# Will this change to a Trainium2 kernel pass its check?

The kernel runs 3 model parts in a row (unet, mamba780, pythia1b) on the 8 cores of one Trainium2 chip. It is written with Tile and Bass and kept as a source tree under src/, which a build step joins into one file. The check builds it, runs it in the instruction-level simulator with the race detector on, and compares the outputs with a reference. The source before the change passes.

## The change

~~~diff
--- a/src/schedule.py
+++ b/src/schedule.py
@@ -71,14 +71,14 @@
     mamba.body(k)
     pythia_load.down(k, ins, 0)
     mamba.share(k)
-    gate(a["ma.pays"])
-    pythia_load.down(k, ins, 1)
     mamba.exchange_rows(k)
     tc.no_sync_barrier()
+    gate(a["ma.parts"])
+    pythia_load.down(k, ins, 1)
+    tc.no_sync_barrier()
+    unet.store(k, outs)
     pythia.enter(k, lambda s, part: busy(k, s, (3, 8)[part]))
     pythia.project(k)
-    tc.no_sync_barrier()
-    unet.store(k, outs)
     pythia.attention(k, lambda s: mamba.finish_rows(k, s))
     mamba.spread(k)
     pythia.outputs(k)
--- a/src/unet/layer.py
+++ b/src/unet/layer.py
@@ -29,5 +29,5 @@
     gather(k.tc, *((a[f"y0.{i}"][:, 0:1280], a[f"un.y0s{i}"][:, :], "R p c -> S p (R c)", None) for i in range(4)))
 def store(k, outs):
     for i in range(4):
-        k.nc.gpsimd.dma_start(out=outs[0][128 * i : 128 * i + 128, :], in_=k.arena[f"y0.{i}"][:, 0:1280])
+        k.nc.sync.dma_start(out=outs[0][128 * i : 128 * i + 128, :], in_=k.arena[f"y0.{i}"][:, 0:1280])
 
~~~

## Review

The diff moves the gate on ma.pays to a gate on ma.parts, puts pythia_load.down part 1 after a barrier, and moves unet.store to the sync queue ahead of pythia.enter. Starting from the hunk in src/schedule.py: what stands around these calls, and what do gate and no_sync_barrier surround there?

~~~text
$ cat -n src/schedule.py | sed -n '1,80p'
1	from src.common import consts
2	from src.common.kit import Kit
3	from src.common.warm import busy, warm
4	from src.mamba import layer as mamba
5	from src.mamba import load as mamba_load
6	from src.mamba import plan as mamba_plan
7	from src.mamba import setup as mamba_setup
8	from src.pythia import layer as pythia
9	from src.pythia import load as pythia_load
10	from src.pythia import plan as pythia_plan
11	from src.pythia import setup as pythia_setup
12	from src.unet import layer as unet
13	from src.unet import load as unet_load
14	from src.unet import plan as unet_plan
15	from src.unet import setup as unet_setup
16	def place(a):
17	    unet_plan.place(a)
18	    mamba_plan.weights(a)
19	    mamba_plan.place(a)
20	    pythia_plan.weights(a)
21	    pythia_plan.place(a)
22	def run(tc, ins, outs):
23	    k = Kit(tc)
24	    a, gate = k.arena, k.stream.after
25	    place(a)
26	    unet_load.first(k, ins)
27	    unet_load.conv(k, ins, "un.w1", "unet_w_c1")
28	    consts.build(k)
29	    unet_setup.pads(k)
30	    pythia_setup.blank(k)
31	    unet_load.vectors(k, ins)
32	    unet_load.columns(k, ins)
33	    mamba_load.vectors(k, ins)
34	    unet.enter(k)
35	    pythia_load.vectors(k, ins)
36	    gate(a["un.H0b1"])
37	    unet_load.conv(k, ins, "un.w2", "unet_w_c2")
38	    unet_load.attention(k, ins)
39	    consts.scan(k)
40	    unet_setup.spread(k, 7, 0, 3)
41	    warm(k, "warm1", 8)
42	    unet.conv1(k)
43	    gate(a["un.H1b1"])
44	    pythia_load.keys(k, ins, 0)
45	    pythia_load.keys(k, ins, 1)
46	    unet_load.output(k, ins)
47	    mamba_load.steps(k, ins)
48	    unet_setup.columns(k)
49	    unet_setup.spread(k, 6, 3, 4)
50	    mamba_setup.vectors(k, 5)
51	    pythia_setup.vectors(k, 4)
52	    warm(k, "warm2", 4)
53	    unet.conv2(k)
54	    pythia_setup.turn_keys(k, 0)
55	    unet_setup.cut(k)
56	    warm(k, "warm3", 2)
57	    gate(a["un.H0b1"])
58	    mamba_load.inputs(k, ins)
59	    mamba_load.outputs(k, ins)
60	    unet.attention(k)
61	    warm(k, "warm4", 4)
62	    unet.finish(k)
63	    pythia_setup.turn_keys(k, 1)
64	    warm(k, "warm5", 4)
65	    gate(a["y0.3"])
66	    pythia_load.attention(k, ins, ("w_q", "w_k", "w_v"))
67	    pythia_load.up(k, ins)
68	    pythia_load.cache(k, ins)
69	    pythia_load.attention(k, ins, ("w_o",))
70	    mamba.enter(k)
71	    mamba.body(k)
72	    pythia_load.down(k, ins, 0)
73	    mamba.share(k)
74	    gate(a["ma.pays"])
75	    pythia_load.down(k, ins, 1)
76	    mamba.exchange_rows(k)
77	    tc.no_sync_barrier()
78	    pythia.enter(k, lambda s, part: busy(k, s, (3, 8)[part]))
79	    pythia.project(k)
80	    tc.no_sync_barrier()
~~~

Lines 71-80 show part 1 of down following gate(a["ma.pays"]) before exchange_rows, and line 24 binds gate to k.stream.after on the Kit from src.common. The path src/common/stream.py is likely its home. What does after do with its tile, on which queue do the loads go, and what makes them wait?

~~~text
$ cat -n src/common/stream.py | sed -n '1,60p'
1	from src.common.order import views
2	RING = 8
3	class Stream:
4	    def __init__(self, tc):
5	        self.tc, self.nc, self.turn, self.gate = tc, tc.nc, 0, None
6	        self.ring = [tc.alloc_semaphore(f"load{i}") for i in range(RING)]
7	    def after(self, tensor):
8	        self.gate = tensor
9	    def _begin(self):
10	        if self.gate is not None:
11	            self.nc.sync.keepalive_nop([self.nc.sync.lower_ap(self.gate[:])])
12	        self.gate = None
13	        return self.nc.sync
14	    def load(self, name, rows):
15	        for tensor, view, src in rows:
16	            sem = self.ring[self.turn % RING]
17	            self.turn += 1
18	            done = {(sem, 16): [tensor[:]] + ([self.gate[:]] if self.gate is not None else [])}
19	            with self.tc.tile_critical(name=f"{name}{self.turn}", done=done):
20	                self._begin().dma_start(out=view, in_=src).then_inc(sem, 16)
21	    def group(self, name, rows, queue=None):
22	        sem = self.ring[self.turn % RING]
23	        self.turn += 1
24	        tensors = [r[0] for r in rows] + ([self.gate] if queue is None and self.gate is not None else [])
25	        with self.tc.tile_critical(name=name, done={(sem, 16 * len(rows)): views(tensors)}):
26	            q = queue or self._begin()
27	            for _, view, src in rows:
28	                q.dma_start(out=view, in_=src).then_inc(sem, 16)
~~~

Stream.after only stores the tensor; lines 9-13 put a keepalive_nop on nc.sync naming that tensor, and lines 14-20 list it in done too. The gated tensor is now ma.parts instead of ma.pays. Where are ma.parts, ma.pays, exchange_rows, down and no_sync_barrier set or used in src?

~~~text
$ grep -rnE 'ma\.parts|ma\.pays|def (exchange_rows|down|share|finish_rows|spread|store|enter|project)\b|no_sync_barrier|py\.(wd|down|w_d|w_down)|w_down|exchange\(' src
src/main.py:11:    spec |= {"pythia1b_" + n: (ALL, None) for n in ("w_o", "w_down")}
src/mamba/tail.py:32:    T, V, pays, tot, xp, res = nc.tensor, nc.vector, a["ma.pays"], a["ma.tot"], a["xp"], a["ma.res"]
src/mamba/layer.py:5:def enter(k):
src/mamba/layer.py:10:def share(k):
src/mamba/layer.py:14:    gather(k.tc, (a["ma.pays"][:, :, :].bitcast(words), a["ma.pay"][:, :].bitcast(words), "R p n -> S p R n", None))
src/mamba/layer.py:17:def exchange_rows(k):
src/mamba/layer.py:19:    scatter(k.tc, a["ma.parts"][:, :, :], a["ma.part"][:, :, :, :].rearrange("p s i c -> p (s i c)"), "R p (S x) -> S p R x", stream=ROWS)
src/mamba/layer.py:20:def finish_rows(k, s):
src/mamba/layer.py:22:def spread(k):
src/mamba/layer.py:25:def store(k, outs):
src/mamba/decay.py:9:def project(k, s):
src/mamba/decay.py:59:def spread(k, s, h, ready, spent):
src/mamba/project.py:64:        def spread(m):
src/mamba/rows.py:26:    V, tot, parts, half, y1s = nc.vector, a["ma.tot"], a["ma.parts"], a["ma.half"], a["ma.y1s"]
src/mamba/plan.py:24:        ("ma.pay", [128, 342], BF16), ("ma.pays", [128, 8, 342], BF16),
src/mamba/plan.py:28:    a.pack("w2", 0, ("ma.parts", [128, 8, 576], BF16))
src/pythia/layer.py:3:def enter(k, fill):
src/pythia/layer.py:5:def project(k):
src/pythia/layer.py:14:def store(k, outs):
src/pythia/mlp.py:30:    T, V, mix, hid, wo, wd, part = nc.tensor, nc.vector, a["py.mix"], a["py.hid"], a["py.wo"], [a["py.wdown0"], a["py.wdown1"]], a["py.part"]
src/pythia/plan.py:16:    a.pack("w1", 0, ("py.wdown0", [128, EARLY, 2048], BF16), ("py.wdown1", [128, UP - EARLY, 2048], BF16))
src/pythia/load.py:25:def down(k, ins, part):
src/pythia/load.py:26:    w, rows = k.arena[f"py.wdown{part}"], ins["pythia1b_w_down"][:, :].rearrange("(t p) n -> p t n", p=128)
src/pythia/load.py:27:    k.stream.load("py.wdown", [(w, w[:, :, :], rows[:, slice(EARLY, UP) if part else slice(0, EARLY), :])])
src/pythia/qkv.py:12:        def project(w, bank):
src/schedule.py:74:    gate(a["ma.pays"])
src/schedule.py:77:    tc.no_sync_barrier()
src/schedule.py:80:    tc.no_sync_barrier()
src/unet/layer.py:4:def spread(k, n, m):
src/unet/layer.py:9:def enter(k):
src/unet/layer.py:30:def store(k, outs):
src/unet/setup.py:23:def spread(k, bank, first, last):
src/unet/qkv.py:12:    def project(acc, w, side):
~~~

The grep shows ma.parts as the target of scatter in mamba/layer.py:19, packed in region w2 at src/mamba/plan.py:28, while py.wdown0 and py.wdown1 are packed in w1 at src/pythia/plan.py:16. Which mamba tiles lie in w1 and w2, with what sizes, and where does ma.pays lie?

~~~text
$ cat -n src/mamba/plan.py | sed -n '1,50p'
1	from src.common.arena import BF16, F32
2	from src.mamba.config import IN, MINE, POS, VAL
3	ROWS = 35
4	G_A, G_O, TAP = 0, 12, 15
5	def tap(m, j):
6	    return TAP + 3 * j + m if m < VAL else TAP + 12 + 2 * j + m - VAL
7	def weights(a):
8	    a.pack("w1", 0, ("ma.wu", [128, IN, MINE + 256], BF16), ("ma.wz", [128, IN, MINE], BF16), ("ma.h", [128, IN, POS], BF16))
9	    a.pack("w2", 0, ("ma.wdt", [128, IN, 6], BF16), ("ma.wo", [128, VAL, 1536], BF16))
10	    a.pack(
11	        "vec", 2560,
12	        ("ma.rows", [ROWS, 128], BF16), ("ma.col", [128, ROWS], F32), ("ma.head", [1, 18], BF16), ("ma.per", [128, 18], F32), ("ma.skip", [128, 3], F32), ("ma.na", [128, 6], F32),
13	    )
14	def place(a):
15	    at = a.pack("u", 32768, ("ma.junk", [128, 1280], BF16), ("ma.dg", [128, 3, 128], F32), ("ma.R", [128, POS], F32), ("ma.x", [128, 2, POS], F32))
16	    at = a.pack("u", at, ("ma.acc", [128, VAL, POS], F32), ("ma.diag", [128, 8, 128], BF16), ("ma.up", [128, 2, POS + 4], BF16))
17	    at = a.pack("u", at, ("ma.uc", [128, VAL + 2, POS], BF16), ("ma.sg", [128, VAL, POS], BF16), ("ma.vd", [128, 3, MINE], BF16), ("ma.link", [128, 768], BF16))
18	    at = a.pack("u", at, ("ma.fade", [128, 6, 768], BF16), ("ma.y", [128, VAL, POS], BF16), ("ma.y2", [128, VAL, POS], BF16), ("ma.yg", [128, VAL, POS], BF16))
19	    a.pack(
20	        "u", at,
21	        ("ma.R3", [96, POS], BF16), ("ma.run", [6, POS], F32), ("ma.lo", [6, POS], BF16), ("ma.dtb", [128, 6], F32),
22	        ("ma.ss", [128, 3, 3], F32), ("ma.rs", [128, 3], F32), ("ma.dt", [128, 3, 6], F32), ("ma.dta", [128, 3, 6], F32), ("ma.d3", [128, 3, 18], BF16), ("ma.nrun", [128, 3, 6], F32),
23	        ("ma.res", [128, 12, 24], BF16), ("ma.mid", [128, 12, 24], F32), ("ma.tot", [128, 27], F32), ("xp", [128, 16, 24], BF16),
24	        ("ma.pay", [128, 342], BF16), ("ma.pays", [128, 8, 342], BF16),
25	    )
26	    a.pack("u", 32768, ("ma.part", [128, 8, 3, 192], BF16), ("ma.y1s", [128, 3, 192], BF16))
27	    a.pack("u", 32768, ("ma.half", [128, 4, 576], F32))
28	    a.pack("w2", 0, ("ma.parts", [128, 8, 576], BF16))
29	    a.pack("u", 32768 + 2560 + 1536 + 1536 + 3072 + 4608 + 2048 + 1568, ("ma.y1", [128, 3, 1536], BF16))
~~~

The earlier grep showed py.wdown0 and py.wdown1 packed from offset 0 of w1 in src/pythia/plan.py:16, with sizes that hang on EARLY and UP. What are EARLY and UP, and which other pythia tiles are placed in w1 and w2 beside them?

~~~text
$ cat -n src/pythia/plan.py | sed -n '1,50p'
1	from src.common.arena import BF16, F32
2	from src.pythia.config import B, EARLY, HEAD, IN, PART, PAST, UP
3	VECTORS = (("g_a", IN), ("b_a", IN), ("g_m", IN), ("b_m", IN), ("b_o", IN), ("b_down", IN), ("b_up", UP), ("b_q", PART), ("b_k", PART), ("b_v", PART))
4	ROWS = sum(n for _, n in VECTORS)
5	def at(name):
6	    first = 0
7	    for n, rows in VECTORS:
8	        if n == name:
9	            return first, first + rows
10	        first += rows
11	def weights(a):
12	    a.pack("w3", 0, *((f"py.{n}", [128, IN, HEAD], BF16) for n in ("wq", "wk", "wv")), ("py.wo", [128, PART, 2048], BF16))
13	    a.pack("kv", 0, ("py.keys", [128, PART, B, PAST], BF16), ("py.v", [128, B, HEAD], BF16))
14	    a.pack("w3", 0, *((f"py.raw{i}", [128, B // 2, HEAD], BF16) for i in (0, 1)))
15	    a.pack("u", 0, ("py.wup", [128, IN, 1024], BF16))
16	    a.pack("w1", 0, ("py.wdown0", [128, EARLY, 2048], BF16), ("py.wdown1", [128, UP - EARLY, 2048], BF16))
17	    a.pack(
18	        "vec", 3200,
19	        ("py.rows", [ROWS, 128], BF16), ("py.col", [128, ROWS], F32), ("py.turn", [128, 2], BF16), ("py.bq", [128, PART], F32),
20	    )
21	def place(a):
22	    small = [128, PART, B]
23	    a.pack(
24	        "u", 59456,
25	        ("py.x2", [128, 12, B], BF16), ("py.mean", [128, B], F32), ("py.var", [128, B], F32), ("py.c", [128, IN, B], F32), ("py.cm", [128, IN, B], F32),
26	        ("py.ha", [128, IN, B], BF16), ("py.hm", [128, IN, B], BF16), ("py.q", small, BF16), ("py.k", small, BF16), ("py.vn", small, F32), ("py.kq", small, F32),
27	        ("py.sT", [128, B], F32), ("py.nm", [B, 1], F32), ("py.tot", [B, 1], F32), ("py.e", [B, PAST + 1], F32), ("py.p", [B, PAST + 1], BF16),
28	        ("py.pT", [128, B], BF16), ("py.dg", [B, B], BF16), ("py.t", small, F32), ("py.mix", small, BF16), ("py.pre", [128, UP, B], F32), ("py.hid", [128, UP, B], BF16),
29	        ("py.xb", [128, IN, B], F32), ("py.part", [128, IN, B], BF16), ("py.y", [128, IN, B], BF16),
30	    )
31	    a.pack("w2", 0, ("py.all", [128, 8, IN * B], BF16))
32	    a.pack("kv", 0, ("py.rowsout", [B, 2048], BF16))
~~~

In w2 ma.parts lies at 0 in src/mamba/plan.py:28, over ma.wdt and ma.wo (line 9), and py.all lies at 0 too (pythia/plan.py:31); w1 at 0 takes py.wdown0 and py.wdown1 over ma.wu, ma.wz, ma.h. EARLY and UP come from an unread config, so the wdown sizes stay open. Hazards: w1 reuse against mamba readers, arrival of ma.parts, y0 overwrite, sync queue blocking. How does rows.py read ma.parts?

~~~text
$ cat -n src/mamba/rows.py | sed -n '1,60p'
1	import concourse.bass as bass
2	from concourse import mybir
3	from src.common.pe import group
4	from src.mamba.config import GROUP, VAL
5	ALU = mybir.AluOpType
6	BANKS = (1, 2, 5, 6)
7	RING = len(BANKS)
8	def partial(k, s, first, last):
9	    nc, a = k.nc, k.arena
10	    T, A, yg, wo, part = nc.tensor, nc.scalar, a["ma.yg"], a["ma.wo"], a["ma.part"]
11	    freed = s.rows
12	    for n in range(first, last):
13	        at, (i, n) = len(freed), divmod(n, 4)
14	        bank = a.bank[BANKS[at % RING]]
15	        if at >= RING:
16	            s.act.hold(T, freed[at - RING])
17	        terms = ((yg[:, m, 128 * i : 128 * i + 128], wo[:, m, 384 * n : 384 * n + 384]) for m in range(VAL))
18	        s.pe.hold(A, s.pe.up(group(T, bank[:, 0:384], terms)))
19	        freed.append(s.act.up(A.copy(out=part[:, 2 * n : 2 * n + 2, i, :], in_=bank[:, 0:384].rearrange("p (s c) -> p s c", c=GROUP))))
20	        s.act.owns(bank)
21	        s.pe.owns(bank)
22	    s.pe.done(yg, wo)
23	    s.act.done(part)
24	def finish(k, s, pid):
25	    nc, a = k.nc, k.arena
26	    V, tot, parts, half, y1s = nc.vector, a["ma.tot"], a["ma.parts"], a["ma.half"], a["ma.y1s"]
27	    up = s.dve.up
28	    up(V.tensor_tensor(out=half[:, :, :], in0=parts[:, 0:4, :], in1=parts[:, 4:8, :], op=ALU.add))
29	    for n in (2, 1):
30	        s.dve.chain(V)
31	        up(V.tensor_tensor(out=half[:, 0:n, :], in0=half[:, 0:n, :], in1=half[:, n : 2 * n, :], op=ALU.add))
32	    s.dve.chain(V)
33	    for i in range(3):
34	        y0 = a[f"y0.{i}"]
35	        up(V.scalar_tensor_tensor(
36	            out=y1s[:, i, :], in0=half[:, 0, GROUP * i : GROUP * i + GROUP], scalar=tot[:, 24 + i : 25 + i], in1=y0[:, bass.ds(pid * GROUP, GROUP)], op0=ALU.mult, op1=ALU.add))
37	        s.dve.owns(y0)
38	    s.dve.done(y1s)
39	    s.dve.owns(tot, parts, half)
~~~

rows.py:28 has nc.vector read parts inside finish, and 33-37 read y0.0 to y0.2, with owns on s.dve. The lines do not show what lands ma.parts. layer.py:19 calls scatter with stream=ROWS: where are scatter, gather, the arena pack rules, keepalive use and the sizes EARLY, UP and IN defined in src?

~~~text
$ grep -rnE 'def (scatter|gather|pack|views|owns|done|hold|_exchange|claim)\b|^(EARLY|UP|IN|MINE|POS|VAL|B|PART|HEAD|PAST|ROWS)\b|^[A-Z, ]+ = |"y0\.|y0\.\{|keepalive|"w[123]"|sync\.dma|gpsimd\.dma|group\(.*queue|queue=' src
src/main.py:2:ALL = ("core_a", "core_b", "hbm")
src/mamba/mix.py:5:ALU = mybir.AluOpType
src/mamba/mix.py:6:TURN, SUM = (2, 3), (6, 7, 2)
src/mamba/mix.py:32:    V, A = nc.vector, nc.scalar
src/mamba/config.py:1:POS, CH, INNER = 384, 1536, 3072
src/mamba/config.py:2:TILES = POS // 128
src/mamba/config.py:3:IN = CH // 128
src/mamba/config.py:4:HEADS, HEAD = 6, 64
src/mamba/config.py:5:MINE = HEADS * HEAD
src/mamba/config.py:6:VAL = MINE // 128
src/mamba/config.py:7:PUT, GET = VAL, VAL + 1
src/mamba/config.py:8:TAPS = 4
src/mamba/config.py:9:EPS = 1e-5
src/mamba/config.py:10:TAIL = 24
src/mamba/config.py:11:SEG = (0, 384, 640, 768)
src/mamba/config.py:12:GROUP = CH // 8
src/mamba/tail.py:7:ALU = mybir.AluOpType
src/mamba/tail.py:8:PART, SUM = 3, 4
src/mamba/tail.py:9:N = 12 * TAIL
src/mamba/tail.py:10:SQ = TAIL + 3
src/mamba/layer.py:4:ROWS = "rows"
src/mamba/layer.py:26:    k.nc.sync.dma_start(out=outs[1][:, :].rearrange("(i p) c -> p i c", p=128), in_=k.arena["ma.y1"][:, :, :])
src/mamba/decay.py:5:ALU = mybir.AluOpType
src/mamba/decay.py:6:ACT = mybir.ActivationFunctionType
src/mamba/decay.py:7:DT, COL, ROW = 2, 3, 2
src/mamba/decay.py:8:PAIRS = ((4, 5), (6, 7))
src/mamba/project.py:6:ALU = mybir.AluOpType
src/mamba/project.py:7:ACT = mybir.ActivationFunctionType
src/mamba/project.py:8:PROJ = (0, 1)
src/mamba/project.py:9:SLOT = {PUT: 1, GET: 2, 0: 0}
src/mamba/setup.py:5:ACT = mybir.ActivationFunctionType
src/mamba/rows.py:5:ALU = mybir.AluOpType
src/mamba/rows.py:6:BANKS = (1, 2, 5, 6)
src/mamba/rows.py:7:RING = len(BANKS)
src/mamba/rows.py:34:        y0 = a[f"y0.{i}"]
src/mamba/plan.py:3:ROWS = 35
src/mamba/plan.py:8:    a.pack("w1", 0, ("ma.wu", [128, IN, MINE + 256], BF16), ("ma.wz", [128, IN, MINE], BF16), ("ma.h", [128, IN, POS], BF16))
src/mamba/plan.py:9:    a.pack("w2", 0, ("ma.wdt", [128, IN, 6], BF16), ("ma.wo", [128, VAL, 1536], BF16))
src/mamba/plan.py:28:    a.pack("w2", 0, ("ma.parts", [128, 8, 576], BF16))
src/mamba/prep.py:6:ALU = mybir.AluOpType
(146 lines in all)
~~~

MINE = 384, IN = 12, VAL = 3 and POS = 384 follow from mamba/config.py, so ma.wu, ma.wz and ma.h fill 15360 + 9216 + 9216 bytes of w1; the listing was cut before scatter, keepalive and the pythia sizes, which stay open. What defines scatter and gather, who takes the ROWS stream, and where are UP and EARLY set?

~~~text
$ grep -rnE 'def (scatter|gather|views)\b|EARLY, ?|EARLY = |UP = |stream=|no_gpsimd_drain|remote|tile_critical\(|y0\.\{?[0-9i]|ma\.y0' src
src/mamba/config.py:12:GROUP = CH // 8
src/mamba/layer.py:19:    scatter(k.tc, a["ma.parts"][:, :, :], a["ma.part"][:, :, :, :].rearrange("p s i c -> p (s i c)"), "R p (S x) -> S p R x", stream=ROWS)
src/mamba/layer.py:24:    gather(k.tc, (a["ma.y1"][:, :, :], a["ma.y1s"][:, :, :], "R p i c -> S p i (R c)", None), stream="y1")
src/mamba/rows.py:34:        y0 = a[f"y0.{i}"]
src/mamba/prep.py:13:    y0, h, ss, rs, junk, col, res, ident = [a[f"y0.{i}"] for i in range(3)], *(a["ma." + n] for n in ("h", "ss", "rs", "junk", "col", "res")), a["ident"]
src/mamba/prep.py:81:            y0 = k.arena[f"y0.{i}"]
src/pythia/config.py:5:UP = 1024 // 128
src/pythia/config.py:9:EARLY = 3
src/pythia/mlp.py:3:from src.pythia.config import B, EARLY, IN, PART, UP
src/pythia/plan.py:2:from src.pythia.config import B, EARLY, HEAD, IN, PART, PAST, UP
src/pythia/plan.py:16:    a.pack("w1", 0, ("py.wdown0", [128, EARLY, 2048], BF16), ("py.wdown1", [128, UP - EARLY, 2048], BF16))
src/pythia/load.py:1:from src.pythia.config import B, EARLY, UP
src/pythia/load.py:27:    k.stream.load("py.wdown", [(w, w[:, :, :], rows[:, slice(EARLY, UP) if part else slice(0, EARLY), :])])
src/schedule.py:65:    gate(a["y0.3"])
src/common/stream.py:19:            with self.tc.tile_critical(name=f"{name}{self.turn}", done=done):
src/common/stream.py:25:        with self.tc.tile_critical(name=name, done={(sem, 16 * len(rows)): views(tensors)}):
src/common/order.py:4:def views(tensors):
src/common/order.py:42:        with self.tc.tile_critical(name=name, done=done):
src/common/exchange.py:3:def gather(tc, *parts, stream=None):
src/common/exchange.py:4:    with tc.collective(replica_groups=GROUPS, shared_outs=[p[0] for p in parts], sems=len(parts), stream=stream) as cc:
src/common/exchange.py:5:        counts = [cc.remote_dma_broadcast_einops(dst, src, remote_sem=sem, repeat=pattern, sizes=sizes) for sem, (dst, src, pattern, sizes) in zip(cc.sems, parts)]
src/common/exchange.py:9:def scatter(tc, dst, src, pattern, stream=None):
src/common/exchange.py:10:    with tc.collective(replica_groups=GROUPS, shared_outs=[dst], sems=1, stream=stream) as cc:
src/common/exchange.py:11:        n = cc.remote_dma_broadcast_einops(dst, src, remote_sem=cc.sems[0], rearrange=pattern)
src/unet/config.py:11:GROUP = 5 * HEAD
src/unet/layer.py:29:    gather(k.tc, *((a[f"y0.{i}"][:, 0:1280], a[f"un.y0s{i}"][:, :], "R p c -> S p (R c)", None) for i in range(4)))
src/unet/layer.py:32:        k.nc.gpsimd.dma_start(out=outs[0][128 * i : 128 * i + 128, :], in_=k.arena[f"y0.{i}"][:, 0:1280])
src/unet/plan.py:41:    a.pack("keep", 0, *((f"y0.{i}", [128, 1536], BF16) for i in range(4)))
~~~

UP = 8 and EARLY = 3, so py.wdown1 covers 12288 to 32768 of w1, over the tail of ma.wu, ma.wz and most of ma.h; exchange.py:10 makes scatter a tc.collective with shared_outs. Open: how arrival in ma.parts reaches a reader on sync, and what no_sync_barrier orders. Where does the library define collective, shared_outs, stream and no_sync_barrier?

~~~text
$ grep -rnE 'def (collective|no_sync_barrier|tile_critical|keepalive_nop|strict_bb_barrier)\b|shared_outs|no_sync_barrier' lib/concourse
(library or docs, not printed)
~~~

The grep pointed to lib/concourse/tile_rust.pyi:823-824 for no_sync_barrier and 849 for tile_critical, and to tile.py:2266-2342 for collective; arrival ordering is still open. Following the schedule.py barrier, what does no_sync_barrier hold in place, and how does a tile_critical with done make a later reader of ma.parts wait?

~~~text
$ cat -n lib/concourse/tile_rust.pyi | sed -n '806,884p'
(library or docs, not printed)
~~~

The barrier and tile_critical entries at tile_rust.pyi:823 and 849 are being read beside this. For the scatter into ma.parts, tile.py:2266 is where the collective is defined: what does it wait on before peers write, what orders its landing with later accesses, and what does the stream argument change?

~~~text
$ cat -n lib/concourse/tile.py | sed -n '2266,2345p'
(library or docs, not printed)
~~~

The tile_rust.pyi lines say that no_sync_barrier, called outside a tile_critical body, holds earlier-traced work of the same basic block before later work on each engine and adds no waits (once a strict barrier follows, its hold no longer counts for any block(), branch or loop beyond that barrier, unless it is called anew there); the tile.py lines cover barrier semaphores and shared_outs, and do not show how arrival reaches a reader, nor do the pyi lines say how done works. Open too: later users of keep, where y0 lies, and of w2. What do the cc lines, keep, py.all and the done and owns code show?

~~~text
$ grep -rnE 'cc\.|"keep"|lower_ap|keepalive|py\.all|def (owns|done|views|pack|_begin)\b|done=done|finish\(k, s|ma\.part"|self\.(own|owned|ends)\b|tc\.(add|wait)' src
src/mamba/layer.py:19:    scatter(k.tc, a["ma.parts"][:, :, :], a["ma.part"][:, :, :, :].rearrange("p s i c -> p (s i c)"), "R p (S x) -> S p R x", stream=ROWS)
src/mamba/layer.py:21:    rows.finish(k, s, k.vpid)
src/mamba/rows.py:10:    T, A, yg, wo, part = nc.tensor, nc.scalar, a["ma.yg"], a["ma.wo"], a["ma.part"]
src/mamba/rows.py:24:def finish(k, s, pid):
src/mamba/plan.py:26:    a.pack("u", 32768, ("ma.part", [128, 8, 3, 192], BF16), ("ma.y1s", [128, 3, 192], BF16))
src/pythia/layer.py:13:    gather(k.tc, (a["py.all"][:, :, :], a["py.part"][:, :, :].rearrange("p n b -> p (n b)"), "R p n -> S p R n", None))
src/pythia/plan.py:31:    a.pack("w2", 0, ("py.all", [128, 8, IN * B], BF16))
src/pythia/finish.py:9:    T, A, V, ident, y, rows, every = nc.tensor, nc.scalar, nc.vector, a["ident"], a["py.y"], a["py.rowsout"], a["py.all"]
src/common/arena.py:10:    ("keep", 12544),
src/common/arena.py:32:    def pack(self, zone, start, *rows):
src/common/stream.py:9:    def _begin(self):
src/common/stream.py:11:            self.nc.sync.keepalive_nop([self.nc.sync.lower_ap(self.gate[:])])
src/common/stream.py:19:            with self.tc.tile_critical(name=f"{name}{self.turn}", done=done):
src/common/order.py:4:def views(tensors):
src/common/order.py:17:    def owns(self, *tensors):
src/common/order.py:19:    def done(self, *tensors):
src/common/order.py:42:        with self.tc.tile_critical(name=name, done=done):
src/common/exchange.py:5:        counts = [cc.remote_dma_broadcast_einops(dst, src, remote_sem=sem, repeat=pattern, sizes=sizes) for sem, (dst, src, pattern, sizes) in zip(cc.sems, parts)]
src/common/exchange.py:6:        for sem, n, part in zip(cc.sems, counts, parts):
src/common/exchange.py:8:            cc.wait_inc(sem, n, acquire=[part[0]])
src/common/exchange.py:11:        n = cc.remote_dma_broadcast_einops(dst, src, remote_sem=cc.sems[0], rearrange=pattern)
src/common/exchange.py:12:        cc.wait_inc(cc.sems[0], n, acquire=[dst])
src/unet/plan.py:41:    a.pack("keep", 0, *((f"y0.{i}", [128, 1536], BF16) for i in range(4)))
src/build.py:67:        self.own = bound(n for n in self.tree.body if n not in self.drop)
src/build.py:71:        if name in self.own:
src/build.py:93:            if not local(n.id) and (n.id in self.own or n.id in self.names):
src/build.py:110:        if isinstance(n, (ast.FunctionDef, ast.AsyncFunctionDef, ast.ClassDef)) and not local(n.name) and n.name in self.own:
~~~

The last grep showed one further end of the exchange: cc.wait_inc in exchange.py:12 acquires dst, here ma.parts; keep holds y0.0 to y0.3 by unet/plan.py:41, and py.all is gathered at pythia/layer.py:13. The done and owns bodies in order.py were not shown, so how Tile applies them stays open. Does the changed kernel pass its check?

## Verdict

1. The change loads py.wdown1 after exchange_rows, gated on ma.parts instead of ma.pays, and stores y0 from nc.sync before pythia.enter.
2. Memory: py.wdown1 covers 12288 to 32768 of w1 (UP 8, EARLY 3), over ma.wu, ma.wz and ma.h. The load now comes later in program order. ma.parts is in w2, so the gate shares no bytes with the load.
3. Arrival: exchange.py:12 acquires ma.parts through wait_inc; stream.py:11 names it to a nop on sync. The pays gate had the same form, with exchange.py:8. That Tile makes the nop wait is likely, not read.
4. Count: stream.py:18 lists ma.parts under the load's semaphore; the nop on sync and finish (rows.py:28), on the vector engine, both read it, so that overlap is two reads. The load needs arrival and old w1 readers, and nothing read makes those need finish: no cycle. The ring turn likely stays the same; layer.py:18 was not read.
5. Reuse: py.all overlays ma.parts in w2. Its gather declares it in shared_outs; that its barrier covers the nop and finish is likely, still open.
6. Store: finish reads y0 and writes y1s, so that overlap is two reads. Sync may stall behind the gate, but no read line makes arrival need sync.
7. The heaviest risk is step 6, a cycle through sync's stall behind the gate; it likely comes out as lost time.

Forecast: passes.

## The check

~~~text
tile_stack_unet_mamba780_pythia1b.py: 45 modules, 1779 lines
Relative error of output 0 in the simulator: 3.511e-03
Relative error of output 1 in the simulator: 5.300e-03
Relative error of output 2 in the simulator: 5.939e-03
1 passed
~~~

## What the pass rests on

The check passed, with relative errors of 3.511e-03, 5.300e-03 and 5.939e-03. How views, owns, done and the critical of a stage hand ma.parts on was left open at src/common/order.py:4-42. What do these lines put into done, and how do they make a stage's engines claim and release a tensor such as parts?

~~~text
$ cat -n src/common/order.py | sed -n '1,60p'
1	from contextlib import contextmanager
2	SETS = 6
3	LINES = ("pe", "act", "dve", "pool", "aux")
4	def views(tensors):
5	    return [t[:] for t in {t.name: t for t in tensors}.values()]
6	class Count:
7	    def __init__(self, tc, name):
8	        self.sem, self.n, self.tensors, self.early = tc.alloc_semaphore(name), 0, [], {}
9	    def up(self, ins, by=1):
10	        ins.then_inc(self.sem, by)
11	        self.n += by
12	        return self.n
13	    def hold(self, engine, n=None):
14	        n = self.n if n is None else n
15	        if n > 0:
16	            engine.wait_ge(self.sem, n)
17	    def owns(self, *tensors):
18	        self.tensors += tensors
19	    def done(self, *tensors):
20	        self.early.setdefault(self.n, []).extend(tensors)
21	    def chain(self, engine):
22	        self.hold(engine)
23	class Section:
24	    def __init__(self, counts):
25	        for c in counts:
26	            c.n, c.tensors, c.early = 0, [], {}
27	        self.pe, self.act, self.dve, self.pool, self.aux = counts
28	        self.rows, self.values, self.sums = [], [], []
29	    def all_own(self, *tensors):
30	        for c in (self.pe, self.act, self.dve, self.pool, self.aux):
31	            if c.n:
32	                c.owns(*tensors)
33	class Sections:
34	    def __init__(self, tc):
35	        self.tc, self.turn = tc, 0
36	        self.sets = [[Count(tc, f"{line}{i}") for line in LINES] for i in range(SETS)]
37	    @contextmanager
38	    def open(self, name):
39	        counts = self.sets[self.turn % SETS]
40	        self.turn += 1
41	        done, s, nc = {}, Section(counts), self.tc.nc
42	        with self.tc.tile_critical(name=name, done=done):
43	            yield s
44	            for c, engine in zip(counts, (nc.tensor, nc.scalar, nc.vector, nc.gpsimd)):
45	                if c.n in c.early and c.tensors:
46	                    c.hold(engine)
47	                    c.up(engine.nop())
48	            for c in counts:
49	                for n, tensors in sorted({**c.early, **({c.n: c.early.get(c.n, []) + c.tensors} if c.n else {})}.items()):
50	                    done[(c.sem, n)] = views(tensors)
~~~

Lines 42-50 show a stage handing its owns tensors into done at the last count of a semaphore, so finish gives parts back at its vector count. Both the sync nop and rows.py:28 rely on arrival through exchange.py:12. Where does lib/concourse/tile.py define wait_inc and its acquire?

~~~text
$ grep -rnE 'def wait_inc|acquire' lib/concourse/tile.py
(library or docs, not printed)
~~~

The grep pointed to lib/concourse/tile.py:727-801 for wait_inc, with acquire as one of its arguments. Whether a narrower acquire is refused at the build or leaves readers without the wait is not shown by it. What do those lines and the assertions in them say of a buffer that acquire leaves out?

~~~text
$ cat -n lib/concourse/tile.py | sed -n '727,806p'
(library or docs, not printed)
~~~

The docstring of wait_inc says that a reader of an acquired buffer waits for arrivals, and that an executing wait need not name a buffer; it holds Pool alone in order. So the acquire of ma.parts in exchange.py:12 can be taken away while the count stays. Does the read at rows.py:28 then go unordered against the peers' writes?

In src/common/exchange.py:12 the acquire of dst makes the accesses of ma.parts, the nop of the moved gate on sync and the vector add at rows.py:28, wait for the peers' sends. The changed order leans on it, as no_sync_barrier adds no wait. Replaced by a wait that executes on Pool and names no buffer, the count is still met but likely nothing orders the vector read after the remote writes. The run should fail with a data race on ma.parts.

~~~diff
--- a/src/common/exchange.py
+++ b/src/common/exchange.py
@@ -9,5 +9,5 @@
 def scatter(tc, dst, src, pattern, stream=None):
     with tc.collective(replica_groups=GROUPS, shared_outs=[dst], sems=1, stream=stream) as cc:
         n = cc.remote_dma_broadcast_einops(dst, src, remote_sem=cc.sems[0], rearrange=pattern)
-        cc.wait_inc(cc.sems[0], n, acquire=[dst])
+        cc.wait_inc(cc.sems[0], n, block_collective=True)
 
~~~

Data race: the race detector likely reports the vector engine's read of ma.parts in src/mamba/rows.py:28 against the remote writes of the scatter, since a Pool wait alone does not order the vector engine.

~~~text
tile_stack_unet_mamba780_pythia1b.py: 45 modules, 1779 lines
Relative error of output 0 in the simulator: 3.511e-03
Relative error of output 1 in the simulator: 5.300e-03
Relative error of output 2 in the simulator: 5.939e-03
1 passed
~~~

The run passed with a Pool wait in place of the acquire, and what orders rows.py:28 there is not shown. The later load of py.wdown1 also leans on done at stream.py:18 for its readers. What do the docs say of done in tile_critical, and of a tensor left out of it?

~~~text
$ grep -rnE 'done=|`done`|done\[' docs
(library or docs, not printed)
~~~

The grep pointed to docs/trainium-docs/programming-models/02-tile.md:135-160: counts run from a section's entry, the drains stay, with a warning, where a tensor written by the context or hand-placed by alloc_sbuf_tensor_at is not listed, and a tile listed under more than one key counts as finished once each of those values has come. A smaller key may therefore be the clean cut. What do the full lines demand of the keys, of the values and of tensors under them?

~~~text
$ cat -n docs/trainium-docs/programming-models/02-tile.md | sed -n '133,164p'
(library or docs, not printed)
~~~

The Tile page says that a key in done gives the count at which the body is through with the tensors under it (with more than one key for a tile, all have to be met), that a semaphore may stand there with an empty list, and that on each path the body has to add just the largest value listed. So py.wdown1 and the gate can be released by a nop that follows the issue of the load. Does a reader of py.wdown1 then lose its order after the transfer?

Under the done of stream.py:18, code after the load whose accesses depend on its use of py.wdown1 or the gate waits until the transfer has added 16. The change issues this load later, after the arrival of ma.parts, and its readers depend on that count. With both tensors released by a separate semaphore, raised by a nop on sync after the issue, the reads of py.wdown1 named at pythia/mlp.py:30 should lose their order after the transfer, and the run should fail with a data race.

~~~diff
--- a/src/common/stream.py
+++ b/src/common/stream.py
@@ -16,8 +16,14 @@
             sem = self.ring[self.turn % RING]
             self.turn += 1
             done = {(sem, 16): [tensor[:]] + ([self.gate[:]] if self.gate is not None else [])}
+            late = name == "py.wdown" and self.gate is not None
+            if late:
+                issued = self.tc.alloc_semaphore("issued")
+                done = {(sem, 16): [], (issued, 1): [tensor[:], self.gate[:]]}
             with self.tc.tile_critical(name=f"{name}{self.turn}", done=done):
                 self._begin().dma_start(out=view, in_=src).then_inc(sem, 16)
+                if late:
+                    self.nc.sync.nop().then_inc(issued, 1)
     def group(self, name, rows, queue=None):
         sem = self.ring[self.turn % RING]
         self.turn += 1
~~~

Data race: the race detector likely reports the load's write of py.wdown1 against a later read of it, since the nop's count says that the transfer was issued, not that it ended.

~~~text
tile_stack_unet_mamba780_pythia1b.py: 45 modules, 1785 lines
E   concourse.bass_interp.WorkerRaceCondition: Worker process crashed during simulation: 1 (exit code 1), 2 (exit code 1), 3 (exit code 1), 4 (exit code 1), 7 (exit code 1), 8 (exit code 1)
E   Worker 1 raised bass_rust.RaceCondition: Single-core race (core 0)
E   READ(timed_kernel/py_wdown1_255) without proper synchronization with prior op WRITE(timed_kernel/py_wdown1_255) that updates load2 to 64, but this READ only waited on load2 >= 48. The prior op is SDMA packets on HWDGE queue of SP (qSPDynamicHW) engines 0,1,2,3,4,5,6,7,8,9,10,11,12,13,14,15 (#52 on engine 0).
E   Prior Instruction I-2443 :  SP DMACopy wait:S[act0]>=8 out=[dt.bfloat16@timed_kernel/py_wdown1_255_set:[[10240, 128], [2048, 5], [1, 2048]]] in=[dt.bfloat16@pythia1b_w_down_set+786432:[[2048, 128], [262144, 5], [1, 2048]]] queue=qSPDynamicHW mode=Copy oob_is_err=True cce_op=AluOpType.bypass single_packet=False ant_dge_precooked=True  update:S[load2]+=16 layer=timed_kernel
E   Current Instruction I-2951 :  PE Matmult wait:S[DMAHOSTGEN0_88]>=128 out=[dt.float32@bank6_set:[[512, 128], [1, 24]]] in=[dt.bfloat16@timed_kernel/py_hid_281_set+72:[[192, 128], [1, 24]], dt.bfloat16@timed_kernel/py_wdown1_255_set:[[10240, 128], [1, 128]]] start_tensor_calc=False stop_tensor_calc=False tile_size=(128, 128) tile_position=(0, 0)  layer=timed_kernel
E   Prior WRITE AP: PhysicalAccessPattern(ap=[[10240, 128], [2048, 5], [1, 2048]], offset=0, dtype=dt.bfloat16, dynamic_ap_info=None, memref='timed_kernel/py_wdown1_255', memsetref='timed_kernel/py_wdown1_255_set', shape_register=None, bass_ap=None)
E   Current READ AP: PhysicalAccessPattern(ap=[[10240, 128], [1, 128]], offset=0, dtype=dt.bfloat16, dynamic_ap_info=None, memref='timed_kernel/py_wdown1_255', memsetref='timed_kernel/py_wdown1_255_set', shape_register=None, bass_ap=None)
E   Shadow view of prior WRITE:2208
E   Shadow view of current READ:1181
E   Prior Instruction Traceback:
E     File "test_sim_stack_unet_mamba780_pythia1b.py", line 1161, in test_tile_stack_unet_mamba780_pythia1b
E       _rtest()
E     File "test_sim_stack_unet_mamba780_pythia1b.py", line 867, in test_tile_stack_unet_mamba780_pythia1b
E       _ret = tile_stack_unet_mamba780_pythia1b_kernel(tc, ins, outs)
E     File "src/main.py:16, in tile_stack_unet_mamba780_pythia1b_kernel
E       schedule__run(tc, ins, outs)
E     File "src/schedule.py:77, in schedule__run
E       pythia_load__down(k, ins, 1)
E     File "src/pythia/load.py:27, in pythia_load__down
E       k.stream.load("py.wdown", [(w, w[:, :, :], rows[:, slice(pythia_config__EARLY, pythia_config__UP) if part else slice(0, pythia_config__EARLY), :])])
E     File "src/common/stream.py:24, in load
E       self._begin().dma_start(out=view, in_=src).then_inc(sem, 16)
E   Current Instruction Traceback:
E     File "test_sim_stack_unet_mamba780_pythia1b.py", line 1161, in test_tile_stack_unet_mamba780_pythia1b
E       _rtest()
E     File "test_sim_stack_unet_mamba780_pythia1b.py", line 867, in test_tile_stack_unet_mamba780_pythia1b
E       _ret = tile_stack_unet_mamba780_pythia1b_kernel(tc, ins, outs)
E     File "src/main.py:16, in tile_stack_unet_mamba780_pythia1b_kernel
E       schedule__run(tc, ins, outs)
E     File "src/schedule.py:84, in schedule__run
E       pythia_layer__outputs(k)
E     File "src/pythia/layer.py:12, in pythia_layer__outputs
E       pythia_mlp__outputs(k)
E     File "src/pythia/mlp.py:36, in pythia_mlp__outputs
E       T.matmul(bank[:, pythia_config__B * n : pythia_config__B * n + pythia_config__B], lhsT=w, rhs=hid[:, t, :], start=n == t == 0, stop=False, skip_group_check=True)
E   caused by RuntimeError: in instruction I-2951: OpDebugInfo(OpDebugInfoData { op_name: None, tensorizer_id: None, filename: Some("tile_stack_unet_mamba780_pythia1b.py"), lineno: Some(1027), bass_funcname: Some("pythia_mlp__outputs"), kernel_name: Some("test_tile_stack_unet_mamba780_pythia1b:timed_kernel"), 
E   (The other workers' errors are in this exception's `raised`, and on stderr.)
1 failed
~~~

## Why

In the changed kernel, src/common/stream.py:18 lists py.wdown1 and the gate under the load's semaphore at 16. By 02-tile.md, where code behind a section with done= depends on how its body uses a listed tile, it waits for that tile's value. The second try released both at a nop's count and raised RaceCondition: the PE matmul at src/pythia/mlp.py:36 read py.wdown1 having waited for load2 >= 48, while the load on the SP queue brings it to 64. No run isolates the load's new place, the gate on ma.parts or the moved y0 store.

The first try slipped in taking the Pool wait to leave the read at src/mamba/rows.py:28 unordered: that run passed, and what orders the read is not shown.

In these runs, py.wdown1 released at its transfer's count held, and released by a nop after the issue it raced.

Read before the verdict: src/schedule.py:1-80, src/common/stream.py:1-60, src/mamba/plan.py:1-50, src/pythia/plan.py:1-50, src/mamba/rows.py:1-60, lib/concourse/tile_rust.pyi:806-884, lib/concourse/tile.py:2266-2345.
